# Will this change to a Trainium2 kernel pass its check?

The kernel runs 3 model parts in a row (gemma, jetmoe, whisper) on the 8 cores of one Trainium2 chip. It is written with Tile and Bass and kept as a source tree under src/, which a build step joins into one file. The check builds it, runs it in the instruction-level simulator with the race detector on, and compares the outputs with a reference. The source before the change passes.

## The change

~~~diff
--- a/src/common/order.py
+++ b/src/common/order.py
@@ -35,15 +35,12 @@
     def __init__(self, k, units, needs):
         self.k, self.units, self.needs = k, units, needs
         self.evacuate, self.pending = None, ""
-        self.loads = []
-    def run(self, names, load=True):
+    def run(self, names):
         for name in names.split():
             assert not self.pending or not self.needs(name, self.pending), (name, self.pending)
             after = self.units.pop(name)()
             self.settle()
             self.evacuate, self.pending = after, name
-            if self.loads and load:
-                self.k.stream.behind([self.loads.pop(0)], self.k.last)
     def settle(self):
         if self.evacuate:
             self.evacuate()
--- a/src/jetmoe/dispatch.py
+++ b/src/jetmoe/dispatch.py
@@ -28,10 +28,11 @@
     return SUMS.one(k.bank[k.map.banks("gathered") :], j)
 def gather_tile(k, b):
     for j in range(ND):
-        k.nc.tensor.matmul(
+        last = k.nc.tensor.matmul(
             gather_place(k, j), x_blocks(k, b)[:, j, :], k.pick[:, b, :],
             start=b == 0 and j % PER_BANK == 0, stop=b == TB - 1, skip_group_check=True,
         )
+    return last
 def slot_scales_prepare(k, b):
     parts = [part[:, b : b + 1] for part in k.rs_parts]
     split(k.nc, *parts, k.rstd[:, b : b + 1])
--- a/src/jetmoe/order.py
+++ b/src/jetmoe/order.py
@@ -75,8 +75,9 @@
         slot_scales(k, earlier)
     last_bank(k)
     k.tc.mark_branch_hint_location(FALL_BACK, "LikelyTaken", [PE, DVE, POOL])
-    gather_tile(k, TB - 1)
+    last = gather_tile(k, TB - 1)
     keep_own_rows(k, TB - 1)
+    return last
 def last_scale(k):
     sum_squares(k, TB - 1)
     scale_tile(k, TB - 1)
--- a/src/jetmoe/routed.py
+++ b/src/jetmoe/routed.py
@@ -44,19 +44,20 @@
 def head(banks):
     return [(j, f) for b in range(banks) for j in range(HEAD) for f in range(PER_BANK * b, min(PER_BANK * (b + 1), NF))]
 def gate_projection(k, p):
-    cut, rows, wait = 6 * PER_BANK, HEAD + 1, k.nc.tensor.wait_ge
-    order = head(6) + [(HEAD, f) for f in range(cut)]
+    cut, rows, wait = 6 * PER_BANK, HEAD + 2, k.nc.tensor.wait_ge
+    order = head(6) + [(j, f) for j in range(HEAD, rows) for f in range(cut)]
     for fs in (range(cut, NF - 1), (NF - 1,)):
         order += [(j, f) for j in range(rows) for f in fs]
     order += [(j, f) for j in range(rows, ND) for f in range(NF)]
+    def last_tile():
+        for _ in shared_products(k, TB - 1):
+            pass
+        k.last_shared.then_inc(p.tile3, 1)
     def turn_all():
         slot_scales(k, TB - 1)
         wait(p.tile3, 3)
         shared_turn(k).then_inc(p.tile3, 1)
-    for _ in shared_products(k, TB - 1):
-        pass
-    k.last_shared.then_inc(p.tile3, 1)
-    before = {(HEAD, 0): turn_all, (0, cut): lambda: wait(p.slots, 1), (0, NF - 1): lambda: wait(p.tile3, 5)}
+    before = {(HEAD, 0): last_tile, (0, cut): turn_all, (0, NF - 1): lambda: wait(p.tile3, 5)}
     Projection(k, p, 0).run(order, before)
 def gate_banks():
     for b in range(N_BANKS):
--- a/src/schedule.py
+++ b/src/schedule.py
@@ -16,10 +16,9 @@
 )
 from src.jetmoe.plan import place_gates, place_x as place_x_jetmoe
 from src.whisper.config import D as D_WHISPER
-from src.whisper.loads import load_first, load_qkv
+from src.whisper.loads import load_first, load_rest
 from src.whisper.order import (
-    before_x, cross_half, early_units, first_norm, first_residual, late_keys, mlp_half as whisper_mlp, queries,
-    self_attention,
+    before_x, cross_half, early_units, first_norm, first_residual, mlp_half as whisper_mlp, queries, self_attention,
 )
 from src.whisper.plan import open_exchange, place_first, place_late, place_middle, place_small, place_x
 def gemma(g, j):
@@ -61,12 +60,11 @@
     registers(j)
     sum_parts(g, 3)
     share_tile(j, 1, lambda: share(g, 3, "z"))
+    take_tile(j, 2)
     output_columns(g, 3)
-    take_tile(j, 2)
     scale_tile(j, 2)
     share_tile(j, 2, lambda: hand_on(3))
-    feed(j, 10, g.ex_out.last_send)
-    last_tile(j)
+    feed(j, 10, last_tile(j))
     for t in range(NT):
         store_gemma(g, t)
     end_gemma(g)
@@ -94,10 +92,9 @@
     for i in range(len(BATCHES)):
         finish_batch(j, i, hand_on)
         if i == 1:
-            load_qkv(w, j.ex.last_send)
+            load_rest(w, j.ex.last_send)
     early_units(w, "K01 K10 T20 T21 K11")
     end(j)
-    late_keys(w)
 def whisper(j, w):
     open_exchange(w)
     place_small(w)
--- a/src/whisper/layer_norm.py
+++ b/src/whisper/layer_norm.py
@@ -7,7 +7,7 @@
     nc, tile = k.nc, k.map.tile
     st = tile("keep", "ln1_st", [T, 3, 6], F32)
     for n, (lo, hi) in enumerate(CHUNKS):
-        arrived = nc.vector.bn_stats(out=st[:, n, :], in_=k.x[:, lo:hi])
+        nc.vector.bn_stats(out=st[:, n, :], in_=k.x[:, lo:hi])
     mv = tile("keep", "ln1_mv", [T, 2], F32)
     nc.vector.bn_aggr(out=mv[:], in_=st[:])
     rstd = tile("keep", "ln1_rstd", [T, 1], F32)
@@ -16,7 +16,6 @@
         nc.vector.tensor_scalar(
             out=k.xn[:, cols], in0=k.x[:, cols], scalar1=mv[:, 0:1], scalar2=rstd[:], op0=ALU.subtract, op1=ALU.mult
         )
-    return arrived
 def ln1_transpose(k):
     pt = k.map.bank("hT", [P, 6, T], BF16)
     pt2 = k.map.bank("hT", [P, 4, T], BF16, turn=1)
--- a/src/whisper/loads.py
+++ b/src/whisper/loads.py
@@ -1,5 +1,4 @@
-from src.common.stream import Load, as_row, by_partition, by_tile, whole
-from src.whisper.config import NK, NM
+from src.common.stream import Load, as_row, by_partition, by_tile, in_steps, whole
 def vectors(k):
     first = [(k.rowsA[n : n + 1], s) for n, s in enumerate(("g_a", "b_a"))]
     first += [(k.b_qkv[:, n], "b_" + s) for n, s in enumerate("qkv")] + [(k.b_ck[:], "b_ck")]
@@ -14,27 +13,20 @@
 def load_first(k):
     keys = [mem(k, 0), *halves(k.w_ck, by_partition(k.ins["w_ck"])), mem(k, 1), mem(k, 2)]
     k.stream.section("whisper_first", [vectors(k)[0], *keys])
-def load_qkv(k, after):
-    w_qkv = [whole(w, by_partition(k.ins["w_" + s])) for w, s in zip(k.w_qkv, "qkv")]
-    k.stream.section("whisper_qkv", [*w_qkv, mem(k, 3)], after=after)
-def load_second(k, after):
-    wo = k.ins["w_o"][:, :].rearrange("(i r) c -> r i c", r=320)
-    mid = k.ins["w_o"][:, :].rearrange("(i r) c -> i r c", r=320)[:, 128:192].rearrange("i (s q) c -> i s (q c)", q=2)
-    full = Load([k.w_oO], [(k.w_oO[:, 0::2], wo[0:128]), (k.w_oO[:, 1::2], wo[192:320])])
-    middle = Load([k.w_oC], [(k.w_oC[:].rearrange("p q c -> p (q c)"), mid)])
-    up_bias = Load([k.b_up], [(k.b_up[:], as_row(k.ins["b_up"]))])
-    k.stream.section("whisper_second", [vectors(k)[1], full, middle, up_bias], after=after, window=(3, 3))
-def middle_loads(k):
-    w_cq = whole(k.w_cq, by_partition(k.ins["w_cq"]))
-    groups = [mem(k, 4), w_cq, mem(k, 5)], halves(k.w_cv, by_partition(k.ins["w_cv"]))
-    return [[piece for load in group for piece in load.pieces] for group in groups]
-def late_loads(k):
+def load_rest(k, after):
     ins = k.ins
-    wco = ins["w_co"][:, :].rearrange("(i r) c -> r i c", r=320)
-    wup = by_partition(ins["w_up"])
-    wd = by_partition(ins["w_down"])
-    co = [(k.w_coO[:, 0::2], wco[0:128]), (k.w_coO[:, 1::2], wco[192:320]), (k.w_coC[:], wco[128:192])]
-    up = [(k.w_up[:, a : a + 1], wup[:, a : a + 1]) for a in range(NK)]
-    down = [(k.w_down[:, m, lo : lo + 640], wd[:, m, lo : lo + 640]) for m in range(NM) for lo in (0, 640)]
-    return co + up + down
+    def by_pair(name):
+        return ins[name][:, :].rearrange("(i r) c -> r i c", r=320)
+    def outer(tile, name):
+        rows = by_pair(name)
+        return Load([tile], [(tile[:, 0::2], rows[0:128]), (tile[:, 1::2], rows[192:320])])
+    w_qkv = [whole(w, by_partition(ins["w_" + s])) for w, s in zip(k.w_qkv, "qkv")]
+    middle = ins["w_o"][:, :].rearrange("(i r) c -> i r c", r=320)[:, 128:192].rearrange("i (s q) c -> i s (q c)", q=2)
+    w_o = [outer(k.w_oO, "w_o"), Load([k.w_oC], [(k.w_oC[:].rearrange("p q c -> p (q c)"), middle)])]
+    w_cv = halves(k.w_cv, by_partition(ins["w_cv"]))
+    w_co = [outer(k.w_coO, "w_co"), Load([k.w_coC], [(k.w_coC[:], by_pair("w_co")[128:192])])]
+    up_bias = Load([k.b_up], [(k.b_up[:], as_row(ins["b_up"]))])
+    mlp = [in_steps(k.w_up, by_partition(ins["w_up"]), 2), in_steps(k.w_down, by_partition(ins["w_down"]), 1)]
+    loads = [*w_qkv, mem(k, 3), vectors(k)[1], mem(k, 4), mem(k, 5), *w_o, whole(k.w_cq, by_partition(ins["w_cq"]))]
+    k.stream.section("whisper_rest", [*loads, *w_cv, *w_co, up_bias, *mlp], after=after)
 
--- a/src/whisper/order.py
+++ b/src/whisper/order.py
@@ -9,7 +9,6 @@
 )
 from src.whisper.cross_kv import kv_units, reads, swap_k, swap_v
 from src.whisper.layer_norm import ln1_normalize, ln1_transpose
-from src.whisper.loads import late_loads, load_second, middle_loads
 from src.whisper.mlp import (
     down, exchange_partials, final_residual, fold_up, gather_output, mlp, reduce_columns, store,
 )
@@ -23,18 +22,14 @@
     constants(k)
     core_registers(k)
     k.bg = Background(k, kv_units(k), reads)
-    k.late = late_loads(k)
-    k.middle = middle_loads(k)
     feature_columns(k, k.rowsA, k.lnA, k.map.bank("ln_rows", [P, NK, 2]))()
     qkv_bias(k)
 def early_units(k, names):
     k.bg.run(names)
     k.bg.settle()
-def late_keys(k):
-    k.stream.behind([piece for pieces in k.middle for piece in pieces], k.last)
 def first_norm(k):
     k.mem_banks, k.kv_banks = "memT", "kv"
-    load_second(k, ln1_normalize(k))
+    ln1_normalize(k)
     k.warm(3, 4)
     ln1_transpose(k)
     k.warm(4, 4)
@@ -47,7 +42,6 @@
     project_qkv(k, 2)
 def self_attention(k):
     run = k.bg.run
-    k.bg.loads += k.late
     self_transposes(k)
     run("K20 T30 T31")
     self_scores(k, 0)
@@ -89,15 +83,15 @@
     spread_cq(k)
     bg.run("V10 V11 V20")
     cross_q(k)
-    bg.run("V21", load=False)
+    bg.run("V21")
     swap_cq(k)
     cross_q_tiles(k)
     bg.settle()
     swap_v(k, 0, 3)
     k.kv_banks = "kv_last"
     k.res2 = residual(k, "residual2", k.x1f, 5, 2, "res2", more=6)
-def value(k, f, load=True):
-    k.bg.run("V%d0 V%d1" % (f, f), load=load)
+def value(k, f):
+    k.bg.run("V%d0 V%d1" % (f, f))
     k.bg.settle()
     swap_v(k, f, f + 1)
 def scores(k):
@@ -108,9 +102,9 @@
     cross_scores(k, 1)
     cross_softmax(k, 1)
     k.nc.scalar.preload_act_table_set("gelu_apprx_tanh_and_others")
-    value(k, 4, load=False)
+    value(k, 4)
     cross_norm(k, 0)
-    value(k, 5, load=False)
+    value(k, 5)
 def mix(k):
     for j, g in ((0, 0), (1, 0), (0, 1), (1, 1)):
         cross_transpose(k, j, g)
@@ -126,7 +120,6 @@
     fold_up(k, (0, 1, 2))
     co_projection(k, lambda: k.warm(2, 3))
     fold_up(k, (3, 4))
-    k.stream.behind(k.bg.loads, k.sums_sent)
     final_residual(k)
     k.warm(4, 6)
 def cross_half(k):
~~~

## Review

The change alters the gate order in src/jetmoe/routed.py, feed and last_tile in src/schedule.py, and the whisper weight loads. What do the gate projection, the turn of the last tile and the semaphores of p look like before the change?

~~~text
$ cat -n src/jetmoe/routed.py | sed -n '1,80p'
1	from src.common.ring import Blocks, Signals
2	from src.common.steps import critical, step
3	from src.common.types import AF, ALU, P
4	from src.jetmoe.config import (
5	    BLOCKS_PER_PIECE, CAP, HEAD, ND, NF, N_BANKS, N_GROUPS, N_PIECES, ONCE, PER_BANK, SUMS, TB,
6	)
7	from src.jetmoe.dispatch import slot_scales, take_slot_scales
8	from src.jetmoe.shared import shared_activate, shared_products, shared_turn, take_turned
9	class Pipeline:
10	    def __init__(self, k):
11	        for name in ("started", "descending", "tile3", "slots", "scaled", "gated", "weighed", "upped", "filled", "summed", "sent"):
12	            setattr(self, name, k.sems.one(name))
13	        for name in ("full", "cut", "turned", "rows"):
14	            setattr(self, name, k.sems.many(name, N_GROUPS))
15	        self.freed = k.ring.freed
16	        self.signal = Signals()
17	def slots_matmul(k, out, lhsT, rhs, first, **how):
18	    if first:
19	        return k.nc.tensor.matmul(out, lhsT, rhs, skip_group_check=True, **how)
20	    reg = k.shape_reg
21	    return k.nc.tensor.matmul(
22	        out.shape_from_register(reg), lhsT, rhs.shape_from_register(reg), skip_group_check=True, **how
23	    )
24	class Projection:
25	    def __init__(self, k, p, phase):
26	        self.k, self.p, self.phase = k, p, phase
27	        self.blocks = Blocks(k.ring, k.nc.tensor, phase * N_PIECES, N_PIECES, BLOCKS_PER_PIECE)
28	    def run(self, order, before=()):
29	        k, p, phase = self.k, self.p, self.phase
30	        before = dict(before)
31	        for j, f in order:
32	            w = self.blocks.at(j * NF + f, P)
33	            before.pop((j, f), lambda: None)()
34	            b, slot = divmod(f, PER_BANK)
35	            mm = slots_matmul(
36	                k, SUMS.one(k.bank, f), w, k.hT[:, j, :],
37	                first=j == 0, start=j == 0 and slot == 0, stop=j == ND - 1,
38	            )
39	            sems = [p.started] if (phase, j, f) == (1, 0, 0) else []
40	            if j == ND - 1 and (slot == PER_BANK - 1 or f == NF - 1):
41	                sems.append(p.filled)
42	            p.signal(mm, *sems, *self.blocks.used(j * NF + f))
43	        assert not before
44	def head(banks):
45	    return [(j, f) for b in range(banks) for j in range(HEAD) for f in range(PER_BANK * b, min(PER_BANK * (b + 1), NF))]
46	def gate_projection(k, p):
47	    cut, rows, wait = 6 * PER_BANK, HEAD + 1, k.nc.tensor.wait_ge
48	    order = head(6) + [(HEAD, f) for f in range(cut)]
49	    for fs in (range(cut, NF - 1), (NF - 1,)):
50	        order += [(j, f) for j in range(rows) for f in fs]
51	    order += [(j, f) for j in range(rows, ND) for f in range(NF)]
52	    def turn_all():
53	        slot_scales(k, TB - 1)
54	        wait(p.tile3, 3)
55	        shared_turn(k).then_inc(p.tile3, 1)
56	    for _ in shared_products(k, TB - 1):
57	        pass
58	    k.last_shared.then_inc(p.tile3, 1)
59	    before = {(HEAD, 0): turn_all, (0, cut): lambda: wait(p.slots, 1), (0, NF - 1): lambda: wait(p.tile3, 5)}
60	    Projection(k, p, 0).run(order, before)
61	def gate_banks():
62	    for b in range(N_BANKS):
63	        yield b, slice(PER_BANK * b, min(PER_BANK * (b + 1), NF))
64	def slot_scale(k, n):
65	    return k.slot_rstd[:].rearrange("p (f s) -> p f s", f=1).to_broadcast([P, n, CAP])
66	def activate_gate(k, p):
67	    nc, mult = k.nc, ALU.mult
68	    for b, fs in gate_banks():
69	        n = fs.stop - fs.start
70	        src, sg, scale = SUMS.of_bank(k.bank[b], n), k.sg[:, fs, :], slot_scale(k, n)
71	        waits = [(p.slots, 1), (p.filled, b + 1)]
72	        step(nc.vector, waits, lambda: nc.vector.tensor_tensor(sg, src, scale, mult), p.scaled)
73	        step(nc.scalar, [(p.scaled, b + 1)], lambda: nc.scalar.activation(sg, sg, AF.Silu), p.gated)
74	    for b, fs in gate_banks():
75	        sg, scale = k.sg[:, fs, :], slot_scale(k, fs.stop - fs.start)
76	        step(nc.vector, [(p.gated, b + 1)], lambda: nc.vector.tensor_tensor(sg, sg, scale, mult), p.weighed)
77	def multiply_up(k, p):
78	    for b, fs in gate_banks():
79	        src, dst, sg = SUMS.of_bank(k.bank[b], fs.stop - fs.start), k.hid[:, fs, :], k.sg[:, fs, :]
80	        waits = [(p.weighed, b + 1), (p.filled, N_BANKS + b + 1)]
~~~

routed.py lines 47 to 60 show turn_all holding a wait of 3 on tile3 and the increments on either side. routed.py imports shared_products, shared_turn, shared_activate and take_turned from src/jetmoe/shared.py. Which tiles, banks and counts of tile3 do they use?

~~~text
$ cat -n src/jetmoe/shared.py | sed -n '1,62p'
1	from src.common.matmul import accumulate, copy, turn
2	from src.common.steps import step
3	from src.common.types import ACT, AF, ALU, BF16, N_CORES, P, ts
4	from src.jetmoe.config import DSL, FSA, FSB, FSJ, FSL, OWN, TB
5	from src.jetmoe.dispatch import turned_blocks
6	def shared_bank(k, b):
7	    return k.bank[k.map.banks("shared")[b]]
8	def shared_products(k, b):
9	    out = shared_bank(k, b)[:, 0 : 2 * FSL].rearrange("p (n f) -> p n f", n=2)
10	    pairs = [(x, k.ws[:, :, n, :]) for n, x in enumerate(turned_blocks(k, b))]
11	    half = len(pairs) // 2
12	    accumulate(k.nc, out, pairs[:half], last=False)
13	    yield
14	    k.last_shared = accumulate(k.nc, out, pairs[half:], first=False)
15	def shared_activate(k, b, sem=None):
16	    nc, bank = k.nc, shared_bank(k, b)
17	    rs, sg, hs = k.rstd[:, b : b + 1], k.sg_shared, k.hs[b]
18	    def by_block(ap):
19	        return ap.rearrange("p (i j) -> p j i", j=FSJ)
20	    def activate():
21	        return nc.scalar.activation(sg[:], bank[:, 0:FSL], AF.Silu, scale=rs)
22	    def multiply():
23	        out, up = hs[:].rearrange("p (j i) -> p j i", j=FSJ), by_block(bank[:, FSL : 2 * FSL])
24	        return nc.vector.scalar_tensor_tensor(out, up, rs, by_block(sg[:]), ALU.mult, ALU.mult)
25	    step(nc.scalar, [(sem, 1)] if sem else [], activate, sem)
26	    step(nc.vector, [(sem, 2)] if sem else [], multiply, sem)
27	def turned_places(k):
28	    bank = k.bank[k.map.banks("shared_turned")][:].bitcast(BF16).rearrange("p (a b q) -> p a b q", a=2, b=TB)
29	    return bank[:, 0], bank[0:FSB, 1]
30	def shared_turn(k):
31	    for place, f in zip(turned_places(k), (slice(0, FSA), slice(FSA, FSL))):
32	        last = turn(k.nc, k.const.ident, [(place[:, b, :], hs[:, f]) for b, hs in enumerate(k.hs)])
33	    return last
34	def take_turned(k):
35	    for a, (place, rows) in enumerate(zip(turned_places(k), (FSA, FSB))):
36	        last = copy(k.nc, ACT, k.hsT[0:rows, a, :].rearrange("p (b q) -> p b q", b=TB), place)
37	    return last
38	def shared_gather(k):
39	    nj = P // 16
40	    return [
41	        k.ex_hidden.everyone(
42	            k.hs_all[:, js, :], src, tracked=True, repeat="R (j i) f -> S (R i) j f", sizes={"j": js.stop - js.start}
43	        )
44	        for src, js in ((k.hsT[:, 0, :], slice(0, nj)), (k.hsT[0:FSB, 1, :], slice(nj, FSJ)))
45	    ]
46	def shared_down_banks(k):
47	    return [k.bank[n] for n in k.map.banks("shared_rows")]
48	def shared_down_products(k, p):
49	    for b in range(TB):
50	        place = shared_down_banks(k)[b // 2][:, ts(b % 2, DSL)]
51	        for j in range(FSJ):
52	            mm = k.nc.tensor.matmul(
53	                place, k.hs_all[:, j, ts(b, P)], k.wsd[:, j, :], start=j == 0, stop=j == FSJ - 1, skip_group_check=True
54	            )
55	            p.signal(mm, *[p.summed] * (j == FSJ - 1))
56	def take_shared_rows(k, p):
57	    for n, bank in enumerate(shared_down_banks(k)):
58	        rows = k.s_send[:, ts(n, 2), :].rearrange("p b f -> p (b f)")
59	        step(k.nc.scalar, [(p.summed, 2 * n + 2)], lambda: k.nc.scalar.copy(rows, bank[:, 0 : 2 * DSL]), p.sent)
60	def shared_rows_exchange(k):
61	    sx = k.sx[0:OWN, :].rearrange("m (r f) -> m r f", r=N_CORES)
62	    k.ex.everyone(sx, k.s_send[:], tracked=True, rearrange="R (S i) b f -> S (i b) R f").wait()
~~~

Projection takes its blocks from src/common/ring.py through Blocks. How does the ring number, wait for and free its pieces, and does the order of use matter?

~~~text
$ cat -n src/common/ring.py | sed -n '1,63p'
1	from dataclasses import dataclass
2	@dataclass
3	class Feed:
4	    ring: "Ring"
5	    first: int
6	    sources: list
7	    def listed(self):
8	        return self.ring.holding(self.first, self.first + len(self.sources))
9	    def load(self, sync):
10	        ring = self.ring
11	        for i, (src, shape) in enumerate(self.sources, self.first):
12	            slot, turn = ring.place(i)
13	            if turn:
14	                sync.wait_ge(ring.freed, ring.before(i) + 1)
15	            size = 1
16	            for extent in shape:
17	                size *= extent
18	            dst = ring.slots[slot][:, 0:size]
19	            if len(shape) == 2:
20	                dst = dst.rearrange("p (a d) -> p a d", a=shape[0])
21	            sync.dma_start(out=dst, in_=src).then_inc(ring.fed[slot], 16)
22	class Ring:
23	    def __init__(self, sems, count, once=0):
24	        self.count, self.first, self.slots = count, count + once, []
25	        self.fed = sems.many("fed", count + once)
26	        self.freed = sems.one("freed")
27	    def place(self, i):
28	        if i < self.first:
29	            return i, 0
30	        turn, slot = divmod(i - self.first, self.count)
31	        return slot, turn + 1
32	    def before(self, i):
33	        slot, turn = self.place(i)
34	        return slot if turn == 1 else i - self.count
35	    def holding(self, first, end):
36	        return [self.slots[n] for n in dict.fromkeys(self.place(i)[0] for i in range(first, end))]
37	    def feed(self, first, sources):
38	        return Feed(self, first, sources)
39	    def take(self, engine, i):
40	        slot, turn = self.place(i)
41	        engine.wait_ge(self.fed[slot], 16 * (turn + 1))
42	        return self.slots[slot]
43	class Signals:
44	    def __init__(self):
45	        self.owed = []
46	    def __call__(self, instruction, *sems):
47	        queue = [*self.owed, *sems]
48	        if queue:
49	            instruction.then_inc(queue[0], 1)
50	        self.owed = queue[1:]
51	class Blocks:
52	    def __init__(self, ring, engine, first, count, per_piece):
53	        self.ring, self.engine, self.first, self.per_piece = ring, engine, first, per_piece
54	        self.left, self.pieces = [per_piece] * count, []
55	    def at(self, n, width):
56	        i, at = divmod(n, self.per_piece)
57	        while len(self.pieces) <= i:
58	            self.pieces.append(self.ring.take(self.engine, self.first + len(self.pieces)))
59	        return self.pieces[i][:, at * width : (at + 1) * width]
60	    def used(self, n):
61	        i = n // self.per_piece
62	        self.left[i] -= 1
63	        return [] if self.left[i] else [self.ring.freed]
~~~

routed.py line 53 calls slot_scales, from src/jetmoe/dispatch.py. Which bank does it write, and who takes its result?

~~~text
$ cat -n src/jetmoe/dispatch.py | sed -n '1,60p'
1	import concourse.bass as bass
2	from src.common.handover import Turned
3	from src.common.matmul import copy, evacuate_scaled
4	from src.common.norms import rsqrt, square_sum
5	from src.common.spread import split
6	from src.common.types import ACT, ALU, DVE, P
7	from src.jetmoe.config import CAP, COLS, D, EPS, MAIN, ND, N_MAIN, PER_BANK, STRIDE, SUMS, TB
8	def input_columns(k, block, t, own):
9	    for tile in k.x_send[t % 2]:
10	        block.release(tile)
11	    sources = [lambda j: own[:, j:MAIN:2], lambda j: own[:, bass.ds(k.rest_at + j, (COLS - MAIN) // 2, 2)]]
12	    Turned(k, block, k.g_own, "outT", t).send(sources, k.x_send[t % 2], (k.x_main[:, t], k.x_rest[:, t]))
13	def turned_blocks(k, tokens):
14	    main = [k.x_main[:, tokens, n // 2, n % 2, :] for n in range(N_MAIN)]
15	    return main + [k.x_rest[:, tokens, j, :] for j in range(ND - N_MAIN)]
16	def sum_squares(k, b):
17	    junk = k.map.tile("junk", f"junk{len(k.junk)}", [P, D])
18	    k.junk.append(junk)
19	    square_sum(k.nc, k.x[b], k.ssq[:, b : b + 1], junk[:])
20	    k.map.free("junk")
21	def norm_scale(k, b):
22	    col = slice(b, b + 1)
23	    k.nc.vector.tensor_scalar(k.mean[:, col], k.ssq[:, col], 1.0 / D, EPS, ALU.mult, ALU.add)
24	    rsqrt(k, k.rstd[:, col], k.mean[:, col])
25	def x_blocks(k, b):
26	    return k.x[b].rearrange("p (q j) -> p j q", j=ND)
27	def gather_place(k, j):
28	    return SUMS.one(k.bank[k.map.banks("gathered") :], j)
29	def gather_tile(k, b):
30	    for j in range(ND):
31	        k.nc.tensor.matmul(
32	            gather_place(k, j), x_blocks(k, b)[:, j, :], k.pick[:, b, :],
33	            start=b == 0 and j % PER_BANK == 0, stop=b == TB - 1, skip_group_check=True,
34	        )
35	def slot_scales_prepare(k, b):
36	    parts = [part[:, b : b + 1] for part in k.rs_parts]
37	    split(k.nc, *parts, k.rstd[:, b : b + 1])
38	    for n, part in enumerate(parts):
39	        copy(k.nc, DVE, k.rs_wide[b][:, n], part.to_broadcast([P, P]))
40	def slot_scales_place(k):
41	    return k.bank[6][:, 2 * STRIDE : 2 * STRIDE + CAP]
42	def slot_scales(k, b):
43	    out = slot_scales_place(k)
44	    for n in range(2):
45	        k.nc.tensor.matmul(
46	            out, k.rs_wide[b][:, n], k.pick[:, b, :], start=False, stop=(b, n) == (TB - 1, 1), skip_group_check=True
47	        )
48	def take_slot_scales(k):
49	    return copy(k.nc, DVE, k.slot_rstd[:], slot_scales_place(k))
50	def evacuate_gathered(k, numbers):
51	    banks = k.bank[k.map.banks("gathered") :]
52	    for n in numbers:
53	        js = slice(PER_BANK * n, min(PER_BANK * (n + 1), ND))
54	        src = SUMS.of_bank(banks[n], js.stop - js.start)
55	        if n % 2 == 0:
56	            gains = k.gT[:, js].rearrange("p (j s) -> p j s", s=1).to_broadcast(src.shape)
57	            k.nc.vector.tensor_tensor(k.hT[:, js, :], src, gains, ALU.mult)
58	        else:
59	            moves = [(k.hT[:, j, :], gather_place(k, j), j) for j in range(js.start, js.stop)]
60	            evacuate_scaled(k.nc, ACT, moves, k.gT)
~~~

What do HEAD, RING, N_PIECES and the blocks per piece come to in src/jetmoe/config.py?

~~~text
$ cat -n src/jetmoe/config.py | sed -n '1,66p'
1	from src.common.matmul import Accumulators
2	from src.common.plan import BANKS
3	from src.common.types import EIGHT, N_CORES, P
4	T = 512
5	TB = T // P
6	D = 2048
7	ND = D // P
8	COLS = 288
9	MAIN = 256
10	N_MAIN = 2 * (D // COLS)
11	E = 8
12	F = 2816
13	NF = F // P
14	FS = 1408
15	FSL = FS // N_CORES
16	FSA, FSB = P, FSL - P
17	FSJ = FSL // 16
18	DSL = D // N_CORES
19	OWN = T // N_CORES
20	QOWN = OWN // TB
21	EPS = 1e-5
22	CAP = 168
23	WIN = 32
24	STRIDE = 170
25	PER_BANK = 3
26	SUMS = Accumulators(PER_BANK, CAP, STRIDE)
27	N_BANKS = 8
28	UNIT = 2048
29	PIECE = 2 * UNIT
30	N_PIECES = ND * F // PIECE
31	BLOCKS_PER_PIECE = PIECE // P
32	RING = 11
33	ONCE = 2
34	HEAD = 3
35	GROUPS = ((0, 6), (6, 6), (12, 2), (14, 2))
36	N_GROUPS = len(GROUPS)
37	DOWN_BANKS = ((0, 3), (3, 3), (6, 3), (9, 3), (12, 2), (14, 2))
38	CUT_BANKS, TURN_BANKS, SUM_BANKS = (BANKS["jetmoe"][name] for name in ("cut", "turned", "sums"))
39	BATCHES = ((0,), (1,), (2, 3))
40	IN_SBUF = (2, 4, 8)
41	DOWN = (
42	    [(r, 2, 0, 16) for r in range(0, 10, 2)]
43	    + [(r, 4, 0, 6) for r in range(10, 22, 4)]
44	    + [(10, 3, 6, 10), (13, 3, 6, 10)]
45	    + [(16, 3, 6, 6), (19, 3, 6, 6)]
46	    + [(16, 3, 12, 4), (19, 2, 12, 4), (21, 1, 12, 4)]
47	)
48	COMPLETE = (7, 11, 14, 14)
49	SEND_BEHIND = 2 * N_PIECES + COMPLETE[0] + 1
50	def input_shard_spec():
51	    return {
52	        "w_gate": (EIGHT, None, None),
53	        "w_up": (EIGHT, None, None),
54	        "w_down": (EIGHT, None, None),
55	        "w_sg": (None, EIGHT),
56	        "w_su": (None, EIGHT),
57	        "w_sd": (None, EIGHT),
58	    }
59	def batch_columns(i):
60	    first, (last, n) = GROUPS[BATCHES[i][0]][0], GROUPS[BATCHES[i][-1]]
61	    return slice(first * P, (last + n) * P)
62	def batch_width(i):
63	    return batch_columns(i).stop - batch_columns(i).start
64	def in_batch(g):
65	    i = next(i for i, groups in enumerate(BATCHES) if g in groups)
66	    return i, GROUPS[g][0] * P - batch_columns(i).start
~~~

slot_scales writes bank 6 from column 340 to 508, the place of f 20 (slot 2). The changed before has no wait on p.slots at (0, 18). Hazards: that overwrite and the ring order with rows HEAD + 2. Which waits stand in gate_section?

~~~text
$ cat -n src/jetmoe/routed.py | sed -n '66,101p'
66	def activate_gate(k, p):
67	    nc, mult = k.nc, ALU.mult
68	    for b, fs in gate_banks():
69	        n = fs.stop - fs.start
70	        src, sg, scale = SUMS.of_bank(k.bank[b], n), k.sg[:, fs, :], slot_scale(k, n)
71	        waits = [(p.slots, 1), (p.filled, b + 1)]
72	        step(nc.vector, waits, lambda: nc.vector.tensor_tensor(sg, src, scale, mult), p.scaled)
73	        step(nc.scalar, [(p.scaled, b + 1)], lambda: nc.scalar.activation(sg, sg, AF.Silu), p.gated)
74	    for b, fs in gate_banks():
75	        sg, scale = k.sg[:, fs, :], slot_scale(k, fs.stop - fs.start)
76	        step(nc.vector, [(p.gated, b + 1)], lambda: nc.vector.tensor_tensor(sg, sg, scale, mult), p.weighed)
77	def multiply_up(k, p):
78	    for b, fs in gate_banks():
79	        src, dst, sg = SUMS.of_bank(k.bank[b], fs.stop - fs.start), k.hid[:, fs, :], k.sg[:, fs, :]
80	        waits = [(p.weighed, b + 1), (p.filled, N_BANKS + b + 1)]
81	        step(k.nc.vector, waits, lambda: k.nc.vector.tensor_tensor(dst, src, sg, ALU.mult), p.upped)
82	def gate_section(k, p):
83	    nc = k.nc
84	    slots = k.ring.holding(0, N_PIECES)
85	    used = [k.hsT, *k.hs, k.sg_shared, k.rstd, k.const.ident, k.sg, k.hT, k.slot_rstd, *k.bank]
86	    used += [k.rs_wide[-1], k.pick, k.ws, k.x_main, k.x_rest]
87	    with critical(k, "gate", {(p.tile3, 5): used + slots}):
88	        k.shape_reg = nc.tensor.shape_register(0)
89	        nc.tensor.move_shape([k.shape_reg], [[(1, k.n_slots)]])
90	        gate_projection(k, p)
91	        shared_activate(k, TB - 1, p.tile3)
92	        step(nc.scalar, [(p.tile3, 4)], lambda: take_turned(k), p.tile3)
93	        step(nc.vector, [(p.tile3, 4)], lambda: take_slot_scales(k), p.slots)
94	        activate_gate(k, p)
95	def up_section(k, p):
96	    freed = {(0, PER_BANK * b): lambda b=b: k.nc.tensor.wait_ge(p.scaled, b + 1) for b in range(N_BANKS)}
97	    slots, once = k.ring.holding(N_PIECES + ONCE, 2 * N_PIECES), k.ring.holding(N_PIECES, N_PIECES + ONCE)
98	    done = {(p.started, 1): [k.hid, *k.bank, *slots], (p.upped, N_BANKS): [k.sg, k.hT, *once]}
99	    with critical(k, "up", done):
100	        Projection(k, p, 1).run(head(N_BANKS) + [(j, f) for j in range(HEAD, ND) for f in range(NF)], freed)
101	        multiply_up(k, p)
~~~

gate_section line 93 lets DVE read bank 6 after tile3 reaches 4, raising slots; without the wait at (0, 18) nothing seen so far holds PE behind that read before (0, 20). gate_section opens critical with a dictionary of tiles, and routed.py uses step. How do critical and step release tiles, and what do they wait for, in src/common/steps.py?

~~~text
$ cat -n src/common/steps.py | sed -n '1,19p'
1	from src.common.types import ALU, as_ap
2	def critical(k, name, done):
3	    return k.tc.tile_critical(name=name, done={key: [as_ap(tile) for tile in tiles] for key, tiles in done.items()})
4	def step(engine, waits, issue, raises=None):
5	    for sem, value in waits:
6	        engine.wait_ge(sem, value)
7	    done = issue()
8	    return done if raises is None else done.then_inc(raises, 1)
9	def gated(nc, func, out, gate, up, scale, scratch, sems=None):
10	    scaled, active, other = scratch
11	    pe, dve, act = sems or (None, None, None)
12	    def behind(*waits):
13	        return waits if sems else ()
14	    def multiply(waits, dst, a, b):
15	        step(nc.vector, waits, lambda: nc.vector.tensor_tensor(out=dst, in0=a, in1=b, op=ALU.mult), dve)
16	    multiply(behind((pe, 1)), scaled, gate, scale)
17	    step(nc.scalar, behind((dve, 1)), lambda: nc.scalar.activation(out=active, in_=scaled, func=func), act)
18	    multiply(behind((pe, 2)), other, up, scale)
19	    multiply(behind((act, 1), (dve, 2)), out, active, other)
~~~

config.py takes BANKS from src/common/plan.py. Which banks are shared, shared_turned and gathered?

~~~text
$ cat -n src/common/plan.py | sed -n '80,159p'
80	    "w_up": _at(_JETMOE, "slot1", 0, 18432),
81	    "land2": _at(_JETMOE, "slot1", 18432, 6144),
82	    "w_down": _at(_JETMOE, "slot4", 0, 15872),
83	    "land": _at(_JETMOE, "slot4", 15872, 8704),
84	    "memT": _at(_JETMOE, "slot8", 0, 15360),
85	    "kv": _at(_JETMOE, "slot8", 15360, 8448),
86	    "kv_in": _at(_JETMOE, "slot7", 0, 6912),
87	    "residual": _JETMOE["early"],
88	    "late1": _at(_JETMOE, "rows", 0, 12288),
89	    "residual2": _at(_JETMOE, "rows", 12288, 3968),
90	    "late2": _JETMOE["arrive"],
91	}
92	PLAN = {"all": _ALL, "gemma": _GEMMA, "jetmoe": _JETMOE, "whisper": _WHISPER}
93	BANKS = {
94	    "gemma": {
95	        "xT": (0, 1, 6),
96	        "k": 2,
97	        "v": 3,
98	        "q": (4, 5),
99	        "rot": 7,
100	        "scores": 6,
101	        "pT": 1,
102	        "mix": 7,
103	        "g_a2": 7,
104	        "g_m2": 2,
105	        "y": (2, 3),
106	        "row_y": 1,
107	        "row_x": 1,
108	        "row_z": (0, 0, 0, 7),
109	        "sum_y": 0,
110	        "sum_x": 6,
111	        "sum_z": (0, 0, 7, 7),
112	        "x1T": 0,
113	        "r2": 6,
114	        "w_gate": (4, 2),
115	        "w_up": (5, 3),
116	        "w_gate_section": (0, 2, 4),
117	        "w_up_section": (1, 3, 5),
118	        "y2": (6, 7, 4),
119	        "y2_sum": (2, 3, 2, 7),
120	    },
121	    "jetmoe": {
122	        "route": 5,
123	        "weigh": 1,
124	        "outT": (1, 1, 7, 7),
125	        "all": tuple(range(N_BANKS)),
126	        "shared": (0, 0, 0, 7),
127	        "shared_turned": 7,
128	        "shared_rows": (6, 7),
129	        "gathered": 1,
130	        "cut": ({"vector": 0, "scalar": 1}, {"vector": 2, "scalar": 3}, {"vector": 4}, {"scalar": 5}),
131	        "turned": ((6, 7), (6, 7), (0, 1), (4, 5)),
132	        "sums": ({"vector": 2, "scalar": 3}, {"vector": 6, "scalar": 7}, {"vector": 0}, {"scalar": 1}),
133	    },
134	    "whisper": {
135	        "ln_rows": 5,
136	        "b_qkv": 4,
137	        "hT": (7, 5),
138	        "x_own": 3,
139	        "qk": 6,
140	        "v": 7,
141	        "qkT": 5,
142	        "qkcT": 7,
143	        "self_scores": (6, 5, 7),
144	        "self_pT": 6,
145	        "self_mix": 5,
146	        "memT_early": (4, 5),
147	        "kv_early": (4, 5),
148	        "memT": (0, 1),
149	        "kv": (2, 3, 4),
150	        "kv_last": (6, 7),
151	        "columns": (5, 6),
152	        "gram": 7,
153	        "cq_rows": 0,
154	        "cq_gb": 5,
155	        "cq": 7,
156	        "cqT": 7,
157	        "cqcT": 5,
158	        "cross_scores": (0, 3),
159	        "cross_pT": (0, 1, 3, 4),
~~~

The plan shows shared tile 3 and shared_turned both in bank 7. Whether Tile adds waits inside a critical section decides the race. Which lines in docs/ describe tile_critical?

~~~text
$ grep -rnE 'tile_critical|critical section' docs
(library or docs, not printed)
~~~

docs/trainium-docs/programming-models/02-tile.md line 118 says that Tile does not make one instruction of a critical body wait for another of the same body. The wait on slots is one of the guards of bank 6; another wait on PE could stand elsewhere. Where do p.slots, p.tile3, wait_ge on the tensor engine and take_slot_scales occur in src/?

~~~text
$ grep -rnE 'p\.slots|p\.tile3|wait_ge|take_slot_scales|slot_scales_place' src
src/jetmoe/dispatch.py:40:def slot_scales_place(k):
src/jetmoe/dispatch.py:43:    out = slot_scales_place(k)
src/jetmoe/dispatch.py:48:def take_slot_scales(k):
src/jetmoe/dispatch.py:49:    return copy(k.nc, DVE, k.slot_rstd[:], slot_scales_place(k))
src/jetmoe/down.py:38:                k.nc.tensor.wait_ge(p.upped, need)
src/jetmoe/down.py:49:    getattr(nc, name).wait_ge(p.full[g], 1)
src/jetmoe/down.py:59:    nc.tensor.wait_ge(p.cut[g], len(CUT_BANKS[g]))
src/jetmoe/down.py:61:        nc.tensor.wait_ge(p.sent, 2)
src/jetmoe/down.py:63:        nc.tensor.wait_ge(p.rows[g - 1], 2)
src/jetmoe/down.py:84:        k.nc.tensor.wait_ge(p.upped, N_BANKS)
src/jetmoe/down.py:102:        k.nc.gpsimd.wait_ge(p.freed, SEND_BEHIND)
src/jetmoe/routed.py:7:from src.jetmoe.dispatch import slot_scales, take_slot_scales
src/jetmoe/routed.py:47:    cut, rows, wait = 6 * PER_BANK, HEAD + 1, k.nc.tensor.wait_ge
src/jetmoe/routed.py:54:        wait(p.tile3, 3)
src/jetmoe/routed.py:55:        shared_turn(k).then_inc(p.tile3, 1)
src/jetmoe/routed.py:58:    k.last_shared.then_inc(p.tile3, 1)
src/jetmoe/routed.py:59:    before = {(HEAD, 0): turn_all, (0, cut): lambda: wait(p.slots, 1), (0, NF - 1): lambda: wait(p.tile3, 5)}
src/jetmoe/routed.py:71:        waits = [(p.slots, 1), (p.filled, b + 1)]
src/jetmoe/routed.py:87:    with critical(k, "gate", {(p.tile3, 5): used + slots}):
src/jetmoe/routed.py:91:        shared_activate(k, TB - 1, p.tile3)
src/jetmoe/routed.py:92:        step(nc.scalar, [(p.tile3, 4)], lambda: take_turned(k), p.tile3)
src/jetmoe/routed.py:93:        step(nc.vector, [(p.tile3, 4)], lambda: take_slot_scales(k), p.slots)
src/jetmoe/routed.py:96:    freed = {(0, PER_BANK * b): lambda b=b: k.nc.tensor.wait_ge(p.scaled, b + 1) for b in range(N_BANKS)}
src/common/stream.py:55:                    sync.wait_ge(*landed[-window[1]])
src/common/stream.py:57:                    sync.wait_ge(*landed[-N_SEMS])
src/common/steps.py:6:        engine.wait_ge(sem, value)
src/common/ring.py:14:                sync.wait_ge(ring.freed, ring.before(i) + 1)
src/common/ring.py:41:        engine.wait_ge(self.fed[slot], 16 * (turn + 1))
~~~

Those lines list no further PE wait between the turn and (0, 20). Bank 6 is read in take_slot_scales through copy, and written by matmul with start. How do copy and the Accumulators places act in src/common/matmul.py, so that the overlap of f 20 with the slot scales is exact?

~~~text
$ cat -n src/common/matmul.py | sed -n '1,47p'
1	from src.common.types import ACT, AF, ALU, BF16, DVE
2	def accumulate(nc, out, pairs, first=True, last=True):
3	    for i, (lhsT, rhs) in enumerate(pairs):
4	        mm = nc.tensor.matmul(out, lhsT, rhs, start=first and i == 0, stop=last and i == len(pairs) - 1)
5	    return mm
6	def accumulate_in_steps(nc, out, pairs, cuts):
7	    for i, (lhsT, rhs) in enumerate(pairs):
8	        nc.tensor.matmul(out, lhsT, rhs, start=i == 0, stop=i == len(pairs) - 1)
9	        if i in cuts:
10	            yield
11	def product(nc, out, lhsT, rhs, **how):
12	    return nc.tensor.matmul(out, lhsT, rhs, start=True, stop=True, **how)
13	def copy(nc, engine, out, in_):
14	    return nc.vector.tensor_copy(out, in_) if engine == DVE else nc.scalar.copy(out=out, in_=in_)
15	def affine(nc, engine, out, in_, gain, bias=None):
16	    if engine == ACT and bias is None:
17	        return nc.scalar.mul(out, in_, gain)
18	    if engine == ACT:
19	        return nc.scalar.activation(out=out, in_=in_, func=AF.Identity, scale=gain, bias=bias)
20	    if bias is None:
21	        return nc.vector.tensor_scalar_mul(out, in_, gain)
22	    return nc.vector.tensor_scalar(out=out, in0=in_, scalar1=gain, scalar2=bias, op0=ALU.mult, op1=ALU.add)
23	def scaled_sum(nc, out, in_, scalar, addend):
24	    return nc.vector.scalar_tensor_tensor(out=out, in0=in_, scalar=scalar, in1=addend, op0=ALU.mult, op1=ALU.add)
25	def turn(nc, ident, moves):
26	    for dst, src in moves:
27	        n = src.shape[0]
28	        last = nc.tensor.transpose(dst, src, ident[0:n, 0:n])
29	    return last
30	def evacuate_scaled(nc, engine, moves, gain):
31	    for dst, src, n in moves:
32	        last = affine(nc, engine, dst, src, gain[:, n : n + 1])
33	    return last
34	def turn_out(k, bank, engine, dst, blocks, dtype=BF16):
35	    p, n = blocks[0].shape
36	    ps = k.map.bank(bank, [n, len(blocks), p], dtype)
37	    turn(k.nc, k.const.ident, [(ps[:, i, :], block) for i, block in enumerate(blocks)])
38	    return copy(k.nc, engine, dst, ps[:].rearrange("n b p -> n (b p)") if len(dst.shape) == 2 else ps[:])
39	class Accumulators:
40	    def __init__(self, per_bank, width, stride):
41	        self.per_bank, self.width, self.stride = per_bank, width, stride
42	    def one(self, banks, n):
43	        at = (n % self.per_bank) * self.stride
44	        return banks[n // self.per_bank][:, at : at + self.width]
45	    def of_bank(self, bank, count):
46	        sums = bank[:, 0 : count * self.stride].rearrange("p (a s) -> p a s", s=self.stride)
47	        return sums[:, :, 0 : self.width]
~~~

matmul.py lines 39 to 47 put f 20 at columns 340 to 508 of bank 6, as dispatch.py lines 40 to 41 put the slot scales; 02-tile.md line 118 leaves the order inside a critical body to the kernel. Does the check report the unordered read and write?

## Verdict

1. The change moves turn_all from (HEAD, 0) to (0, cut), with cut = 6 * 3 = 18, and so drops the wait on p.slots that stood there.
2. slot_scales writes bank 6, columns 2 * 170 to 2 * 170 + 168 (dispatch.py 40 to 41). f 20 has 20 = 6 * 3 + 2, so SUMS gives it the same columns.
3. Before, take_slot_scales (routed.py 93, DVE, after tile3 reaches 4) raised slots, and PE waited for it at (0, 18).
4. Now PE raises tile3 to 4 through shared_turn at (0, 18), then runs (0, 18), (0, 19) and (0, 20). Its next tile3 wait, for 5, stands at (0, 21). That count comes from ACT's take_turned, not from DVE's copy. Tile does not make one instruction of a critical body wait for another of the same body, and both are in the gate body, so the DVE read and the PE write are unordered.
5. Bank 7 is closed: PE waits for tile3 3 before shared_turn and for 5 before (0, 21).
6. The ring is closed for the gate: 13 slots take all 11 pieces without reuse, and pieces 0, 1 and 2 are freed in order, at (0, 21), (1, 21) and (3, 21).
7. The race weighs most.

Forecast: data race.

## The check

~~~text
tile_stack_gemma_jetmoe_whisper.py: 50 modules, 3259 lines
E   concourse.bass_interp.WorkerRaceCondition: Worker process crashed during simulation: 1 (exit code 1), 2 (exit code 1), 3 (exit code 1), 4 (exit code 1), 5 (exit code 1), 6 (exit code 1), 7 (exit code 1), 8 (exit code 1)
E   Worker 1 raised bass_rust.PsumBankConflict: PSUM bank conflict (core 0): DVE READ(jetmoe_all_130_3824) and the earlier PE WRITE(jetmoe_all_130_3824) both use PSUM bank 6, partitions 0-31, and nothing orders them: the earlier instruction is PE instruction #2926 and engine DVE is only synchronized with PE instructions through #2922. Two engines may not access one 2048-byte PSUM bank within the same 32-partition quadrant at the same time, reads included and whether or not their bytes overlap (here partitions 0-127 on PE and 0-127 on DVE): the bank is one single-ported RAM per partition and the hardware does not arbitrate. On trn2 the NEFF runs to completion and NRT reports TRAINIUM_NC_ERROR_TYPE_PSUM_COLLISION (NRT_EXEC_COMPLETED_WITH_ERR, code 1004), a colliding read can return corrupted data and a colliding Activation or DVE write is mostly dropped; measured for every pairing of a PE write, an Activation read or write and a DVE read or write in one block, clean across quadrants and across banks. Order the two with a semaphore wait, or put them on different banks. (neuron-cc's sche
E   Prior Instruction I-6915 :  PE Matmult out=[dt.float32@jetmoe_all_130_3824_set:[[512, 128], [1, 168]]$shape0] in=[dt.bfloat16@jetmoe_hT_3803_set+168:[[2688, 128], [1, 168]]$shape0, dt.bfloat16@jetmoe_slot1_2342_set+1024:[[4096, 128], [1, 128]]] start_tensor_calc=False stop_tensor_calc=False tile_size=(128, 128) tile_position=(0, 0)  layer=timed_kernel
E   Current Instruction I-7190 : DVE TensorCopy wait:S[Activation_88]>=117 out=[dt.float32@jetmoe_slot_rstd_3806_set:[[168, 128], [1, 168]]] in=[dt.float32@jetmoe_all_130_3824_set+340:[[512, 128], [1, 168]]]  update:S[slots]++1 layer=timed_kernel
E   Prior WRITE AP: PhysicalAccessPattern(ap=[[512, 128], [1, 109]], offset=0, dtype=dt.float32, dynamic_ap_info=None, memref='jetmoe_all_130_3824', memsetref='jetmoe_all_130_3824_set', shape_register=None, bass_ap=None)
E   Current READ AP: PhysicalAccessPattern(ap=[[512, 128], [1, 168]], offset=340, dtype=dt.float32, dynamic_ap_info=None, memref='jetmoe_all_130_3824', memsetref='jetmoe_all_130_3824_set', shape_register=None, bass_ap=None)
E   Prior Instruction Traceback:
E     File "test_sim_stack_gemma_jetmoe_whisper.py", line 1161, in test_tile_stack_gemma_jetmoe_whisper
E       _rtest()
E     File "test_sim_stack_gemma_jetmoe_whisper.py", line 867, in test_tile_stack_gemma_jetmoe_whisper
E       _ret = tile_stack_gemma_jetmoe_whisper_kernel(tc, ins, outs)
E     File "src/main.py:17, in tile_stack_gemma_jetmoe_whisper_kernel
E       schedule__run_program(*layers)
E     File "src/schedule.py:114, in schedule__run_program
E       schedule__jetmoe(g, j, w)
E     File "src/schedule.py:77, in schedule__jetmoe
E       jetmoe_order__projections(j, w.x_landing)
E     File "src/jetmoe/order.py:95, in jetmoe_order__projections
E       jetmoe_routed__gate_section(k, k.p)
E     File "src/jetmoe/routed.py:91, in jetmoe_routed__gate_section
E       jetmoe_routed__gate_projection(k, p)
E     File "src/jetmoe/routed.py:61, in jetmoe_routed__gate_projection
E       jetmoe_routed__Projection(k, p, 0).run(order, before)
E     File "src/jetmoe/routed.py:35, in run
E       mm = jetmoe_routed__slots_matmul(
E     File "src/jetmoe/routed.py:21, in jetmoe_routed__slots_matmul
E       return k.nc.tensor.matmul(
E   Current Instruction Traceback:
E     File "test_sim_stack_gemma_jetmoe_whisper.py", line 1161, in test_tile_stack_gemma_jetmoe_whisper
E       _rtest()
E     File "test_sim_stack_gemma_jetmoe_whisper.py", line 867, in test_tile_stack_gemma_jetmoe_whisper
E       _ret = tile_stack_gemma_jetmoe_whisper_kernel(tc, ins, outs)
E     File "src/main.py:17, in tile_stack_gemma_jetmoe_whisper_kernel
E       schedule__run_program(*layers)
E     File "src/schedule.py:114, in schedule__run_program
E       schedule__jetmoe(g, j, w)
E     File "src/schedule.py:77, in schedule__jetmoe
E       jetmoe_order__projections(j, w.x_landing)
E     File "src/jetmoe/order.py:95, in jetmoe_order__projections
E       jetmoe_routed__gate_section(k, k.p)
...
E       return common_matmul__copy(k.nc, common_types__DVE, k.slot_rstd[:], jetmoe_dispatch__slot_scales_place(k))
E     File "src/common/matmul.py:14, in common_matmul__copy
E       return nc.vector.tensor_copy(out, in_) if engine == common_types__DVE else nc.scalar.copy(out=out, in_=in_)
E   (The other workers' errors are in this exception's `raised`, and on stderr.)
1 failed
~~~

## Finding the cause

The check answered that the read and write collide: DVE's copy from bank 6 at +340 and PE's matmul at offset 0 of that bank, from hT+168 (j 1) and slot1+1024, block 8 of piece 1, so n = 32 + 8 = 40 = 22 + 18, f 18. Does the check pass once turn_all stands at (HEAD + 1, 0) and (0, cut) waits for p.slots again?

The message names PSUM bank 6: DVE's TensorCopy into jetmoe_slot_rstd, from offset 340, against PE's Matmult of j 1, f 18 at offset 0, with nothing to order them. The copy is take_slot_scales (routed.py, gate_section), which waits for tile3 4 and raises slots. PE raises tile3 to 4 in turn_all and, in the changed before, runs turn_all at (0, cut), directly ahead of f 18 to 20, which lie in bank 6. The change put turn_all in the entry that held wait(p.slots, 1) and dropped that wait; PE next waits at (0, NF - 1), for tile3 5, which the ACT copy raises. With rows at HEAD + 2, row HEAD + 1 offers 18 matmuls in banks 0 to 5 between the turn and bank 6.

~~~diff
--- a/src/jetmoe/routed.py
+++ b/src/jetmoe/routed.py
@@ -57,7 +57,8 @@
         slot_scales(k, TB - 1)
         wait(p.tile3, 3)
         shared_turn(k).then_inc(p.tile3, 1)
-    before = {(HEAD, 0): last_tile, (0, cut): turn_all, (0, NF - 1): lambda: wait(p.tile3, 5)}
+    before = {(HEAD, 0): last_tile, (HEAD + 1, 0): turn_all}
+    before |= {(0, cut): lambda: wait(p.slots, 1), (0, NF - 1): lambda: wait(p.tile3, 5)}
     Projection(k, p, 0).run(order, before)
 def gate_banks():
     for b in range(N_BANKS):
~~~

The bank 6 conflict should go away, since PE waits for slots 1 before f 18, and no cycle should arise because DVE needs tile3 4, which PE raises earlier at (HEAD + 1, 0). The check likely passes; the moved feed and the whisper loads are the remaining doubt.

~~~text
tile_stack_gemma_jetmoe_whisper.py: 50 modules, 3260 lines
Relative error of output 0 in the simulator: 7.934e-03
Relative error of output 1 in the simulator: 8.977e-03
Relative error of output 2 in the simulator: 1.011e-02
1 passed
~~~

## Why

In src/jetmoe/routed.py the change put turn_all in the (0, cut) entry of before, where PE had waited for p.slots 1. PE thus raised tile3 to 4 and went on to f 18 to 20 in PSUM bank 6, while DVE's take_slot_scales, released by tile3 4, read the slot scales from that bank. PE's next tile3 wait, for 5, comes only at (0, NF - 1), after those writes. The first run reported PsumBankConflict between the copy, from offset 340, and PE's matmul of f 18 at offset 0: one bank, different bytes. The patch moved turn_all to (HEAD + 1, 0) and restored the wait, and the check passed; the runs do not separate the two edits.

In these runs, bank 6 passed with PE waiting for p.slots 1 before f 18, and failed without that wait.

Read before the verdict: src/jetmoe/routed.py:1-80, src/jetmoe/shared.py:1-62, src/common/ring.py:1-63, src/jetmoe/dispatch.py:1-60, src/jetmoe/config.py:1-66, src/jetmoe/routed.py:66-101, src/common/steps.py:1-19, src/common/plan.py:80-159, src/common/matmul.py:1-47.
